# Will this change to a Trainium2 kernel pass its check?

The kernel runs 3 model parts in a row (lintf, moonenc, read2) on the 8 cores of one Trainium2 chip. It is written with Tile and Bass and kept as a source tree under src/, which a build step joins into one file. The check builds it, runs it in the instruction-level simulator with the race detector on, and compares the outputs with a reference. The source before the change passes.

## The change

~~~diff
--- a/src/lintf/merge.py
+++ b/src/lintf/merge.py
@@ -6,15 +6,14 @@
 from src.lintf.project import DONE
 from src.moonenc import config as MC
 from src.order import N
-ROWS, SUMS = (48, 96), (4, 2)
+ROWS, SUMS = (48, 96), (2, 4)
 PE, DV, AC = 4, 10, 4
 def halves(K, g):
     return [banks.bank(K.pairs, SUMS[g] + n)[: ROWS[g], :] for n in range(2)]
 def residual(K, g):
     pe, L, M, c, rows = K.pe, K.l, K.lm, K.c, ROWS[g]
     if g == 0:
-        pe.wait_ge(M.ac2, mix.AC)
-        pe.wait_ge(M.dv2, mix.DV)
+        pe.wait_ge(M.dv2, 2)
         for n in ("xo", "b_o"):
             pe.wait_ge(K.ring[N["l." + n] % RING], 16 * (N["l." + n] // RING + 1))
     else:
@@ -27,21 +26,24 @@
     pe, act, c = K.pe, K.act, K.c
     for n in ("l.b_mup", "m.g_a0", "m.g_m0", "m.g_a1", "m.g_m1"):
         pe.wait_ge(K.ring[N[n] % RING], 16 * (N[n] // RING + 1))
-    pe.wait_ge(K.lm.dv2, 2)
-    up, gains = banks.half(K.pairs, 2)[:, :8], banks.half(K.pairs, 3)[: MC.KP, :16]
+    up, gains = banks.half(K.pairs, 0)[:, :8], banks.half(K.pairs, 1)[: MC.KP, :16]
     vectors.turn(pe, c, up, C.VEC_UP, 1, 512, 4)
     vectors.turn(pe, c, gains, MC.VEC, 4, MC.D, MC.KB).then_inc(K.vec, 1)
     act.wait_ge(K.vec, 3)
     vectors.out(act, c.cols[:, C.B_UP : C.B_UP + 4], up, 1, 4).then_inc(K.vec, 1)
     vectors.out(act, c.cols[: MC.KP, MC.GAIN : MC.GAIN + 16], gains, 4, MC.KB).then_inc(K.vec, 1)
-def sums(K, g, n):
+def sums(K, g, n, part):
     pe, L, M = K.pe, K.l, K.lm
-    pe.wait_ge(M.land_mix[g], 16)
+    if n == part == 0:
+        pe.wait_ge(M.land_mix[g], 16)
     if g == n == 0:
-        for w in ("wo0", "wo1"):
-            pe.wait_ge(K.ring[N["l." + w] % RING], 16 * (N["l." + w] // RING + 1))
+        load = N[f"l.wo{part}"]
+        pe.wait_ge(K.ring[load % RING], 16 * (load // RING + 1))
     at = slice(512 * n, 512 * n + 512)
-    mm.chain(pe, halves(K, g)[n], [(L.mixA[:, r, : ROWS[g]], L.wo[:, r, at]) for r in range(8)], start=False).then_inc(M.pe3, 1)
+    pairs = [(L.mixA[:, r, : ROWS[g]], L.wo[:, r, at]) for r in range(4 * part, 4 * part + 4)]
+    last = mm.chain(pe, halves(K, g)[n], pairs, start=False, stop=part == 1)
+    if part:
+        last.then_inc(M.pe3, 1)
 def moments(K, g, n):
     dve, pool, L, M, rows, dv0 = K.dve, K.pool, K.l, K.lm, ROWS[g], g * DV
     st, mv = L.st[:rows, g], L.mv[:rows, g]
--- a/src/lintf/mix.py
+++ b/src/lintf/mix.py
@@ -4,7 +4,7 @@
 PE, DV, AC = 6, 5, 4
 TURNED_K = (range(3), range(3, 5))
 SLOTS = (range(3), range(3, 5))
-OUT, TURNED = (4, 6), (5, 7)
+SCORES, OUT, TURNED = (2, 4), (4, 6), (5, 7)
 def turned_k(K, g):
     pe, act, L, M = K.pe, K.act, K.l, K.lm
     tiles = TURNED_K[g]
@@ -19,20 +19,20 @@
     pe, L, M = K.pe, K.l, K.lm
     pe.wait_ge(M.dv1, DONE[g]["q"])
     if g:
-        pe.wait_ge(M.dv2, 2)
-        pe.wait_ge(K.vec, 5)
+        pe.wait_ge(M.dv2, DV)
+        pe.wait_ge(M.ac2, AC)
     for i in range(3):
         tok = slice((3 * g + i) * P, (3 * g + i + 1) * P)
         for h in range(2):
             rows = slice(64 * h, 64 * h + 64)
-            out = banks.bank(K.pairs, 2 + h)[:, i * P : (i + 1) * P]
+            out = banks.bank(K.pairs, SCORES[g] + h)[:, i * P : (i + 1) * P]
             m = pe.matmul(out, L.kT[rows, tok], L.qT[rows, tok], start=True, stop=True, skip_group_check=True)
             if i == 2:
                 m.then_inc(M.pe2, 1)
 def masked(K, g, h):
     dve, L, M = K.dve, K.l, K.lm
     dve.wait_ge(M.pe2, g * PE + 2 + h)
-    src = banks.bank(K.pairs, 2 + h)[:, : 3 * P].rearrange("p (i t) -> p i t", t=P)
+    src = banks.bank(K.pairs, SCORES[g] + h)[:, : 3 * P].rearrange("p (i t) -> p i t", t=P)
     mask = K.c.mask[:].unsqueeze(1).to_broadcast([P, 3, P])
     dve.tensor_tensor(L.A[:, h, 3 * g : 3 * g + 3, :], src, mask, OP.mult).then_inc(M.dv2, 1)
 def states(K, g):
--- a/src/lintf/mlp.py
+++ b/src/lintf/mlp.py
@@ -4,7 +4,7 @@
 from src.lintf import config as C
 from src.lintf import merge, mix
 from src.order import N
-DOWN = (7, 1, 7, 1, 7, 0)
+UP, DOWN = (2, 3, 6), (7, 1, 7, 1, 7, 0)
 def up(K, g):
     pe, act, L, M, c = K.pe, K.act, K.l, K.lm, K.c.cols
     i, n = C.PIECES[g // 2]
@@ -14,7 +14,7 @@
     rows = L.h2A[:, 1024 * i : 1024 * (i + n)].rearrange("p (s i j r) -> p j i s r", s=8, i=n, j=8)
     if g >= 2:
         pe.wait_ge(M.dv2 if g == 2 else M.hid, 2 * mix.DV if g == 2 else 2 * (g - 3) + 2)
-    acc = banks.bank(K.pairs, 4 + g % 3)
+    acc = banks.bank(K.pairs, UP[g % 3])
     for k in range(2):
         m = 2 * (g % 2) + k
         out = acc[:, k * n * P : (k + 1) * n * P].rearrange("p (i s r) -> p i s r", i=n, r=16)
@@ -44,6 +44,7 @@
 def send(K, p):
     pool, L, M = K.pool, K.l, K.lm
     i, n = C.SENDS[p]
+    pool.wait_ge(M.land_h3, 16)
     pool.wait_ge(M.pd, (i + n + 1) // 2)
     pool.wait_ge(M.pa, (i + n) // 2)
     dst, src = L.got[:, i : i + n, : C.NEXT], L.part[:, i : i + n, : C.NEXT]
--- a/src/lintf/program.py
+++ b/src/lintf/program.py
@@ -33,15 +33,15 @@
     project.elu_dve(K, 0, "q")
     project.v_out(K, 0)
     mix.scores(K, 0)
-    spin(0, 2)
+    merge.columns(K)
     for h in range(2):
         mix.masked(K, 0, h)
     mix.states(K, 0)
-    spin(0, 2)
+    spin(6, 1)
     mix.outputs(K, 0)
     mix.divided(K, 0)
     project.in_order(K)
-    spin(0, 5)
+    merge.residual(K, 0)
     mix.turned(K, 0)
 def crossed(K, spin):
     for n in "kq":
@@ -50,18 +50,18 @@
         project.elu_dve(K, 1, n)
     project.sums(K, 1, "v")
     project.v_out(K, 1)
-    merge.columns(K)
-    merge.residual(K, 0)
+    for n in range(2):
+        merge.sums(K, 0, n, 0)
     mix.turned_k(K, 1)
     mix.scores(K, 1)
     for h in range(2):
         mix.masked(K, 1, h)
     mix.states(K, 1)
-    merge.sums(K, 0, 0)
+    merge.sums(K, 0, 0, 1)
     merge.moments(K, 0, 0)
     mix.outputs(K, 1)
     mix.divided(K, 1)
-    merge.sums(K, 0, 1)
+    merge.sums(K, 0, 1, 1)
     mix.turned(K, 1)
     merge.moments(K, 0, 1)
     merge.normed(K, 0)
@@ -70,10 +70,11 @@
     merge.turned(K, 0)
     merge.spread(K, 0)
     K.act.preload_act_table(AF.Gelu_apprx_tanh)
-    spin(4, 4)
+    spin(6, 4)
 def last(K):
     for n in range(2):
-        merge.sums(K, 1, n)
+        for part in range(2):
+            merge.sums(K, 1, n, part)
         merge.moments(K, 1, n)
     for g in range(3):
         mlp.up(K, g)
--- a/src/lintf/project.py
+++ b/src/lintf/project.py
@@ -30,6 +30,7 @@
             pe.wait_ge(M.ac1, 9)
     else:
         pe.wait_ge(M.land_x, 16)
+        pe.wait_ge(K.vec, 5)
         if s == "v":
             pe.wait_ge(M.dv1, 28)
             pe.wait_ge(M.ac1, V[0])
--- a/src/order.py
+++ b/src/order.py
@@ -2,9 +2,9 @@
 REST = (
     "l.x0", "l.x1", "l.x2", "l.g_a", "l.b_a", "l.g_m", "l.b_m", "l.b_k", "l.b_q", "l.wk", "l.wq", "l.wv", "l.b_v", "l.wo0",
     "l.b_mup", "m.g_a0", "m.g_m0", "m.g_a1", "m.g_m1", "l.b_o", "l.b_mdown", "m.b_dn",
-    ("lm", "land_mix0", 16), ("lm", "out_mix0", 16), "l.wo1", "l.wu", "l.wd",
-    ("lm", "land_h1", 16), ("lm", "out_h0", 32), "r.tab0",
-    ("lm", "land_h3", 16), ("lm", "out_h1", 32), "m.wq0", "m.wk0", "m.wv0",
+    ("lm", "land_mix0", 16), ("lm", "out_mix0", 16), "l.wo1", "l.wu",
+    ("lm", "land_h1", 16), ("lm", "out_h0", 32), "l.wd",
+    ("lm", "land_h3", 16), ("lm", "out_h1", 32), "r.tab0", "m.wq0", "m.wk0", "m.wv0",
     ("lm", "land_p2", 16), ("lm", "out_p", 48), "m.wo0", "r.tab1",
     ("mm", "land_qkv0", 16), ("mm", "out_qkv0", 32), "m.up0", "m.b_up0", "m.dn0",
     ("mm", "land_mix0", 16), ("mm", "out_mix0", 16), "m.wq1", "m.wk1", "m.wv1", "r.tab2", ("mm", "peC", 3), "m.wo1", ("mm", "peC", 8), "m.up1", "m.b_up1",
~~~

## Review

The diff reorders calls in src/lintf/program.py and moves PSUM banks in merge.py, mix.py and mlp.py. This read of program.py, taken from the diff's hunks, asks what order the phases take and which spin calls surround them.

~~~text
$ cat -n src/lintf/program.py | sed -n '1,80p'
1	from src.common import banks, exchange, warm
2	from src.common.names import AF
3	from src.lintf import merge, mix, mlp, norm1, project
4	from src.moonenc import program as moonenc
5	from src.moonenc.project import tables
6	from src.read2 import fill
7	from src.read2.config import WINDOWS
8	def start(K):
9	    K.c.make(K.pool, K.made)
10	    K.pool.memset(K.l.va[:], 1.0).then_inc(K.made, 1)
11	    K.pool.memset(K.l.state[:], 0.0).then_inc(K.made, 1)
12	    exchange.credit(K.pool, K.lm.ready, K.lm.out_ready)
13	    K.c.picker(K.nc, K.made)
14	    K.pe.wait_ge(K.made, 3)
15	def first(K, spin):
16	    norm1.rows(K)
17	    norm1.turns(K, 0)
18	    norm1.columns(K)
19	    spin(7, 3)
20	    norm1.turns(K, 1)
21	    norm1.turns(K, 2)
22	    spin(7, 2)
23	    norm1.out(K)
24	    project.sums(K, 0, "k", lambda: norm1.own_turns(K))
25	    norm1.own_out(K)
26	    norm1.own_spread(K)
27	    project.elu_act(K, 0, "k")
28	    project.sums(K, 0, "q")
29	    project.elu_dve(K, 0, "k")
30	    project.elu_act(K, 0, "q")
31	    mix.turned_k(K, 0)
32	    project.sums(K, 0, "v")
33	    project.elu_dve(K, 0, "q")
34	    project.v_out(K, 0)
35	    mix.scores(K, 0)
36	    spin(0, 2)
37	    for h in range(2):
38	        mix.masked(K, 0, h)
39	    mix.states(K, 0)
40	    spin(0, 2)
41	    mix.outputs(K, 0)
42	    mix.divided(K, 0)
43	    project.in_order(K)
44	    spin(0, 5)
45	    mix.turned(K, 0)
46	def crossed(K, spin):
47	    for n in "kq":
48	        project.sums(K, 1, n)
49	        project.elu_act(K, 1, n)
50	        project.elu_dve(K, 1, n)
51	    project.sums(K, 1, "v")
52	    project.v_out(K, 1)
53	    merge.columns(K)
54	    merge.residual(K, 0)
55	    mix.turned_k(K, 1)
56	    mix.scores(K, 1)
57	    for h in range(2):
58	        mix.masked(K, 1, h)
59	    mix.states(K, 1)
60	    merge.sums(K, 0, 0)
61	    merge.moments(K, 0, 0)
62	    mix.outputs(K, 1)
63	    mix.divided(K, 1)
64	    merge.sums(K, 0, 1)
65	    mix.turned(K, 1)
66	    merge.moments(K, 0, 1)
67	    merge.normed(K, 0)
68	    merge.residual(K, 1)
69	    spin(6, 5)
70	    merge.turned(K, 0)
71	    merge.spread(K, 0)
72	    K.act.preload_act_table(AF.Gelu_apprx_tanh)
73	    spin(4, 4)
74	def last(K):
75	    for n in range(2):
76	        merge.sums(K, 1, n)
77	        merge.moments(K, 1, n)
78	    for g in range(3):
79	        mlp.up(K, g)
80	        if g == 1:
~~~

The read gave the phase order of program.py lines 15 to 80 and the spin calls, but stopped at line 80 before any binding of spin. The end of the file, after line 80, is read next: what binds spin, and what follows mlp.up in last?

~~~text
$ cat -n src/lintf/program.py | sed -n '78,140p'
78	    for g in range(3):
79	        mlp.up(K, g)
80	        if g == 1:
81	            merge.normed(K, 1)
82	    merge.turned(K, 1)
83	    merge.spread(K, 1)
84	    mlp.up(K, 3)
85	    merge.kept(K)
86	    for i in range(3):
87	        mlp.down(K, i)
88	    tables(K)
89	    moonenc.prepare(K)
90	    mlp.send(K, 0)
91	    for g in range(4, 8):
92	        mlp.up(K, g)
93	    for i in (3, 4):
94	        mlp.down(K, i)
95	    mlp.send(K, 1)
96	    mlp.down(K, 5)
97	    mlp.send(K, 2)
98	def run(K):
99	    def spin(bank, count):
100	        warm.spin(K.pe, K.c.ident, banks.bank(K.pairs, bank), count)
101	    start(K)
102	    spin(4, 15)
103	    first(K, spin)
104	    crossed(K, spin)
105	    last(K)
106	    K.act.preload_act_table(AF.Exp)
107	    mlp.bias(K)
108	    mlp.total(K, 0)
109	    fill.window(K, WINDOWS[0])
110	    spin(4, 3)
111	    for p in (1, 2):
112	        mlp.total(K, p)
113	    mlp.result(K)
~~~

Program.py lines 15 to 80 showed merge.residual, merge.columns and mix calls interleaved with spin. The merge.py hunks in the diff change residual, columns and sums; this read asks which waits, banks and increments merge.py holds.

~~~text
$ cat -n src/lintf/merge.py | sed -n '1,80p'
1	from src.common import banks, exchange, mm, norm, vectors
2	from src.common.names import AF, OP
3	from src.common.stream import RING
4	from src.lintf import config as C
5	from src.lintf import mix
6	from src.lintf.project import DONE
7	from src.moonenc import config as MC
8	from src.order import N
9	ROWS, SUMS = (48, 96), (4, 2)
10	PE, DV, AC = 4, 10, 4
11	def halves(K, g):
12	    return [banks.bank(K.pairs, SUMS[g] + n)[: ROWS[g], :] for n in range(2)]
13	def residual(K, g):
14	    pe, L, M, c, rows = K.pe, K.l, K.lm, K.c, ROWS[g]
15	    if g == 0:
16	        pe.wait_ge(M.ac2, mix.AC)
17	        pe.wait_ge(M.dv2, mix.DV)
18	        for n in ("xo", "b_o"):
19	            pe.wait_ge(K.ring[N["l." + n] % RING], 16 * (N["l." + n] // RING + 1))
20	    else:
21	        pe.wait_ge(M.dv2, mix.DV + 2)
22	    for n, out in enumerate(halves(K, g)):
23	        at = slice(512 * n, 512 * n + 512)
24	        pairs = [(c.ones[0:1, :rows], c.rows[C.ROW_O : C.ROW_O + 1, at]), (c.ident[:96, :rows], L.xo[:, at])]
25	        mm.chain(pe, out, pairs, stop=False)
26	def columns(K):
27	    pe, act, c = K.pe, K.act, K.c
28	    for n in ("l.b_mup", "m.g_a0", "m.g_m0", "m.g_a1", "m.g_m1"):
29	        pe.wait_ge(K.ring[N[n] % RING], 16 * (N[n] // RING + 1))
30	    pe.wait_ge(K.lm.dv2, 2)
31	    up, gains = banks.half(K.pairs, 2)[:, :8], banks.half(K.pairs, 3)[: MC.KP, :16]
32	    vectors.turn(pe, c, up, C.VEC_UP, 1, 512, 4)
33	    vectors.turn(pe, c, gains, MC.VEC, 4, MC.D, MC.KB).then_inc(K.vec, 1)
34	    act.wait_ge(K.vec, 3)
35	    vectors.out(act, c.cols[:, C.B_UP : C.B_UP + 4], up, 1, 4).then_inc(K.vec, 1)
36	    vectors.out(act, c.cols[: MC.KP, MC.GAIN : MC.GAIN + 16], gains, 4, MC.KB).then_inc(K.vec, 1)
37	def sums(K, g, n):
38	    pe, L, M = K.pe, K.l, K.lm
39	    pe.wait_ge(M.land_mix[g], 16)
40	    if g == n == 0:
41	        for w in ("wo0", "wo1"):
42	            pe.wait_ge(K.ring[N["l." + w] % RING], 16 * (N["l." + w] // RING + 1))
43	    at = slice(512 * n, 512 * n + 512)
44	    mm.chain(pe, halves(K, g)[n], [(L.mixA[:, r, : ROWS[g]], L.wo[:, r, at]) for r in range(8)], start=False).then_inc(M.pe3, 1)
45	def moments(K, g, n):
46	    dve, pool, L, M, rows, dv0 = K.dve, K.pool, K.l, K.lm, ROWS[g], g * DV
47	    st, mv = L.st[:rows, g], L.mv[:rows, g]
48	    dve.wait_ge(M.pe3, g * PE + 1 + n)
49	    last = norm.moments(dve, st[:, n : n + 1], halves(K, g)[n], 512)
50	    if n == 0:
51	        return
52	    last.then_inc(M.dv3, 1)
53	    dve.wait_ge(M.dv3, dv0 + 1)
54	    dve.bn_aggr(mv, st).then_inc(M.dv3, 1)
55	    dve.wait_ge(M.dv3, dv0 + 2)
56	    dve.tensor_scalar(mv[:, 1:2], mv[:, 1:2], C.EPS, None, OP.add).then_inc(M.dv3, 1)
57	    pool.wait_ge(M.dv3, dv0 + 3)
58	    norm.inverse(pool, L.rstd[:rows, g : g + 1], mv[:, 1:2], K.c.half[:rows]).then_inc(M.po3, 1)
59	def normed(K, g):
60	    dve, act, L, M, rows, dv0 = K.dve, K.act, K.l, K.lm, ROWS[g], g * DV
61	    half, mean, rstd, nmr = halves(K, g), L.mv[:rows, g, 0:1], L.rstd[:rows, g : g + 1], L.nmr[:rows, g : g + 1]
62	    dve.wait_ge(M.po3, g + 1)
63	    norm.minus(dve, nmr, mean, rstd).then_inc(M.dv3, 1)
64	    if g:
65	        for e in (dve, act):
66	            e.wait_ge(M.pe3, PE)
67	    norm.center(dve, L.xh2[:rows, :512], half[0], mean, rstd).then_inc(M.dv3, 1)
68	    act.wait_ge(M.dv3, dv0 + 4)
69	    norm.center_act(act, L.xh2[:rows, 512:], half[1], nmr, rstd).then_inc(M.ac3, 1)
70	def turned(K, g):
71	    pe, act, dve, L, M, c, rows = K.pe, K.act, K.dve, K.l, K.lm, K.c.cols, ROWS[g]
72	    pe.wait_ge(M.dv3, g * DV + 5)
73	    pe.wait_ge(M.ac3, g * AC + 1)
74	    if g == 0:
75	        pe.wait_ge(M.dv1, DONE[1]["q"])
76	    x = L.xh2[:rows].rearrange("p (c j) -> p j c", j=8)
77	    for n, blocks in enumerate((range(5), range(5, 8))):
78	        out = banks.half(K.pairs, n)
79	        mm.turn(pe, K.c.ident, [(out[:, (j % 5) * rows : (j % 5 + 1) * rows], x[:, j, :]) for j in blocks]).then_inc(M.pe3, 1)
80	    for j in range(8):
~~~

Program.py lines 35 to 65 showed the order of mix.scores, states, outputs and turned. The mix.py hunks move the group 1 scores to banks 4 and 5; this read asks which banks states and outputs use and which waits order them.

~~~text
$ cat -n src/lintf/mix.py | sed -n '1,80p'
1	from src.common import banks, exchange, mm
2	from src.common.names import AF, OP, P
3	from src.lintf.project import DONE, V
4	PE, DV, AC = 6, 5, 4
5	TURNED_K = (range(3), range(3, 5))
6	SLOTS = (range(3), range(3, 5))
7	OUT, TURNED = (4, 6), (5, 7)
8	def turned_k(K, g):
9	    pe, act, L, M = K.pe, K.act, K.l, K.lm
10	    tiles = TURNED_K[g]
11	    out = banks.half(K.pairs, 7)
12	    pe.wait_ge(M.dv1, DONE[g]["k"])
13	    pe.wait_ge(*((M.ac2, AC) if g else (M.dv1, 25)))
14	    mm.turn(pe, K.c.ident, [(out[:, n * P : (n + 1) * P], L.kT[:, c * P : (c + 1) * P]) for n, c in enumerate(tiles)]).then_inc(M.pe2, 1)
15	    act.wait_ge(M.pe2, g * PE + 1)
16	    dst = L.ktok[:, tiles[0] : tiles[-1] + 1, :].rearrange("p c e -> p (c e)")
17	    act.activation(dst, out[:, : len(tiles) * P], AF.Copy).then_inc(M.ac2, 1)
18	def scores(K, g):
19	    pe, L, M = K.pe, K.l, K.lm
20	    pe.wait_ge(M.dv1, DONE[g]["q"])
21	    if g:
22	        pe.wait_ge(M.dv2, 2)
23	        pe.wait_ge(K.vec, 5)
24	    for i in range(3):
25	        tok = slice((3 * g + i) * P, (3 * g + i + 1) * P)
26	        for h in range(2):
27	            rows = slice(64 * h, 64 * h + 64)
28	            out = banks.bank(K.pairs, 2 + h)[:, i * P : (i + 1) * P]
29	            m = pe.matmul(out, L.kT[rows, tok], L.qT[rows, tok], start=True, stop=True, skip_group_check=True)
30	            if i == 2:
31	                m.then_inc(M.pe2, 1)
32	def masked(K, g, h):
33	    dve, L, M = K.dve, K.l, K.lm
34	    dve.wait_ge(M.pe2, g * PE + 2 + h)
35	    src = banks.bank(K.pairs, 2 + h)[:, : 3 * P].rearrange("p (i t) -> p i t", t=P)
36	    mask = K.c.mask[:].unsqueeze(1).to_broadcast([P, 3, P])
37	    dve.tensor_tensor(L.A[:, h, 3 * g : 3 * g + 3, :], src, mask, OP.mult).then_inc(M.dv2, 1)
38	def states(K, g):
39	    pe, act, L, M = K.pe, K.act, K.l, K.lm
40	    slots = SLOTS[g]
41	    act.wait_ge(K.made, 9)
42	    pe.wait_ge(M.ac2, g * AC + 1)
43	    pe.wait_ge(M.ac1, V[g])
44	    acc = banks.bank(K.pairs, 7)
45	    for s in slots:
46	        out = acc[:, (s - slots[0]) * 130 : (s - slots[0] + 1) * 130]
47	        last = mm.chain(pe, out, [(L.ktok[:, c, :], L.va[:, c].rearrange("p h e -> p (h e)")) for c in range(s + 1)])
48	    last.then_inc(M.pe2, 1)
49	    act.wait_ge(M.pe2, g * PE + 4)
50	    src = acc[:, : len(slots) * 130].rearrange("p (s e) -> p s e", e=130)
51	    for h in range(2):
52	        rows, cols = slice(64 * h, 64 * h + 64), slice(65 * h, 65 * h + 65)
53	        act.activation(L.state[rows, slots[0] : slots[-1] + 1, cols], src[rows, :, cols], AF.Copy).then_inc(M.ac2, 1)
54	def outputs(K, g):
55	    pe, L, M = K.pe, K.l, K.lm
56	    pe.wait_ge(M.dv2, g * DV + 2)
57	    pe.wait_ge(M.ac1, V[g])
58	    for i in range(3 * g, 3 * g + 3):
59	        tok = slice(i * P, (i + 1) * P)
60	        out = banks.bank(K.pairs, OUT[g])[:, (i % 3) * 130 : (i % 3 + 1) * 130]
61	        for h in range(2):
62	            last = mm.chain(pe, out[:, 65 * h : 65 * h + 65], [(L.A[:, h, i, :], L.va[:, i, h, :])], start=h == 0, stop=i == 0)
63	        if i in (1, 4):
64	            pe.wait_ge(M.ac2, g * AC + 3)
65	        if i:
66	            last = mm.chain(pe, out, [(L.qT[:, tok], L.state[:, i - 1, :])], start=False)
67	    last.then_inc(M.pe2, 1)
68	def divided(K, g):
69	    dve, L, M = K.dve, K.l, K.lm
70	    dve.wait_ge(M.pe2, g * PE + 5)
71	    tiles = slice(3 * g, 3 * g + 3)
72	    out = banks.bank(K.pairs, OUT[g])[:, :390].rearrange("p (i h e) -> p i h e", i=3, h=2)
73	    den = L.den[:, tiles, :]
74	    dve.tensor_scalar(den, out[:, :, :, 64], 1e-6, None, OP.add).then_inc(M.dv2, 1)
75	    dve.wait_ge(M.dv2, g * DV + 3)
76	    dve.reciprocal(den, den).then_inc(M.dv2, 1)
77	    dve.wait_ge(M.dv2, g * DV + 4)
78	    mix = L.mix[:, tiles, :].rearrange("p i (h e) -> p i h e", h=2)
79	    dve.tensor_tensor(mix, out[:, :, :, 0:64], den.unsqueeze(3).to_broadcast([P, 3, 2, 64]), OP.mult).then_inc(M.dv2, 1)
80	def turned(K, g):
~~~

Program.py showed project.sums, v_out and in_order ahead of the moved calls. The project.py hunk adds a wait on K.vec of 5; this read asks which banks the projections use, and which counts their increments reach.

~~~text
$ cat -n src/lintf/project.py | sed -n '1,80p'
1	from src.common import banks
2	from src.common.names import AF, OP, P
3	from src.common.stream import RING
4	from src.lintf import config as C
5	from src.lintf import norm1
6	from src.order import N
7	BANKS = ({"q": 4, "k": 5, "v": 6}, {"q": 0, "k": 1, "v": 6})
8	SUMS = ({"k": 6, "q": 7, "v": 8}, {"k": 9, "q": 10, "v": 11})
9	RELU = ({"k": 10, "q": 12}, {"k": 15, "q": 17})
10	DONE = ({"k": 26, "q": 27}, {"k": 29, "q": 30})
11	V = (14, 19)
12	BIAS = {"q": 0, "k": P, "v": 2 * P}
13	def loaded(K, engine, *names):
14	    for n in names:
15	        engine.wait_ge(K.ring[N["l." + n] % RING], 16 * (N["l." + n] // RING + 1))
16	def in_order(K):
17	    L, M = K.l, K.lm
18	    K.dve.wait_ge(M.land_x, 16)
19	    src = L.hB[:].rearrange("p s (b r) -> p b s r", r=16)
20	    K.dve.tensor_copy(L.hO[:].rearrange("p (b s r) -> p b s r", s=8, r=16), src).then_inc(M.dv1, 1)
21	def sums(K, g, s, meanwhile=None):
22	    pe, L, M = K.pe, K.l, K.lm
23	    acc = banks.bank(K.pairs, BANKS[g][s])[:, : C.HALF]
24	    row = slice(C.ROW_QK, C.ROW_QK + 1)
25	    ones = K.c.ones[row, :].unsqueeze(1).to_broadcast([1, 3, P])
26	    if g == 0:
27	        pe.wait_ge(K.vec, 2)
28	        loaded(K, pe, "w" + s, "b_" + s)
29	        if s == "v":
30	            pe.wait_ge(M.ac1, 9)
31	    else:
32	        pe.wait_ge(M.land_x, 16)
33	        if s == "v":
34	            pe.wait_ge(M.dv1, 28)
35	            pe.wait_ge(M.ac1, V[0])
36	    second = L.hB[:].rearrange("p s (j i r) -> p j i s r", j=8, i=3)
37	    w = {"q": L.wq, "k": L.wk, "v": L.wv}[s]
38	    acc3 = acc.rearrange("p (i t) -> p i t", i=3)
39	    bias = K.c.rows[row, BIAS[s] : BIAS[s] + P]
40	    if s != "v":
41	        pe.matmul(acc3, bias, ones, start=True, stop=False)
42	    else:
43	        pe.matmul(acc3, K.c.ones[row, :], bias.unsqueeze(1).to_broadcast([1, 3, P]), start=True, stop=False, skip_group_check=True)
44	    for n, j in enumerate(norm1.OUT):
45	        if n == 3 and meanwhile:
46	            meanwhile()
47	        if g == 0 and s == "k":
48	            pe.wait_ge(M.ac1 if j < 4 else M.dv1, 3 + j if j < 4 else norm1.out_done(j))
49	        stop = j == norm1.OUT[-1]
50	        if s != "v":
51	            rhs = L.hT[:, j, :] if g == 0 else second[:, j]
52	            out = acc if g == 0 else acc.rearrange("p (i s r) -> p i s r", i=3, s=8)
53	            last = pe.matmul(out, w[:, j, :], rhs, start=False, stop=stop)
54	        else:
55	            for i in range(3):
56	                at = i * P if g == 0 else (3 * j + i) * P
57	                tokens = (L.hT[:, j] if g == 0 else L.hO)[:, at : at + P]
58	                last = pe.matmul(acc[:, i * P : (i + 1) * P], tokens, w[:, j, :], start=False, stop=stop, skip_group_check=True)
59	    last.then_inc(M.pe1, 1)
60	def elu_act(K, g, s):
61	    act, L, M = K.act, K.l, K.lm
62	    e = L.e[:, "qk".index(s), :]
63	    act.wait_ge(M.pe1, SUMS[g][s])
64	    if g == 1:
65	        act.wait_ge(M.dv1, DONE[0][s])
66	    act.activation(e, banks.bank(K.pairs, BANKS[g][s])[:, : C.HALF], AF.Relu, scale=-1.0).then_inc(M.ac1, 1)
67	    act.wait_ge(M.ac1, RELU[g][s])
68	    act.activation(e, e, AF.Exp, scale=-1.0).then_inc(M.ac1, 1)
69	def elu_dve(K, g, s):
70	    dve, L, M = K.dve, K.l, K.lm
71	    out = (L.qT if s == "q" else L.kT)[:, g * C.HALF : (g + 1) * C.HALF]
72	    src = banks.bank(K.pairs, BANKS[g][s])[:, : C.HALF]
73	    dve.wait_ge(M.ac1, RELU[g][s] + 1)
74	    dve.scalar_tensor_tensor(out, src, 1.0, L.e[:, "qk".index(s), :], OP.add, OP.max).then_inc(M.dv1, 1)
75	def v_out(K, g):
76	    act, L, M = K.act, K.l, K.lm
77	    act.wait_ge(M.pe1, SUMS[g]["v"])
78	    act.wait_ge(K.made, 9)
79	    src = banks.bank(K.pairs, BANKS[g]["v"])[:, : C.HALF].rearrange("p (i h e) -> p i h e", i=3, h=2)
80	    act.activation(L.va[:, 3 * g : 3 * g + 3, :, 0:64], src, AF.Copy).then_inc(M.ac1, 1)
~~~

The reads of program.py, merge.py, mix.py and project.py gave order, waits and banks as far as they went; merge.py and mix.py stopped at turned, line 80. Open hazards: columns on banks 0 and 1 without the dv2 wait, mlp.up on banks 2 and 3, l.wo0 rows, K.vec counts. Which definitions and uses of banks.bank and banks.half exist in src?

~~~text
$ grep -rnE '^def (bank|half|pair|turn|out|spin|chain)\b|banks\.[a-z]+\(|return pairs|pairs\[' src
src/schedule.py:23:    K.pairs, K.ring, K.c = banks.place(nc), stream.ring(tc), Consts(nc)
src/common/mm.py:1:def chain(pe, out, pairs, start=True, stop=True):
src/common/mm.py:6:def turn(pe, ident, pairs):
src/common/warm.py:2:def spin(pe, ident, bank, count):
src/common/banks.py:4:def bank(pairs, k):
src/common/banks.py:5:    return pairs[k // 2][:, k % 2, :]
src/common/banks.py:6:def half(pairs, k):
src/common/banks.py:7:    return pairs[k // 2][:, k % 2, :].bitcast(BF)
src/common/vectors.py:2:def turn(pe, c, psum, at, n, width, blocks):
src/common/vectors.py:9:def out(act, cols, psum, n, blocks):
src/moonenc/mlp.py:16:        out = banks.half(K.pairs, 6 * n)
src/moonenc/mlp.py:19:        src, dst = banks.half(K.pairs, 6 * n)[: C.KP, : 2 * C.OWN], M.mT[:, 2 * n : 2 * n + 2, :].rearrange("p b t -> p (b t)")
src/moonenc/mlp.py:26:    warm.spin(pe, K.c.ident, banks.bank(K.pairs, 1), 1)
src/moonenc/mlp.py:29:    acc = banks.bank(K.pairs, 1)[: C.OWN, : C.D]
src/moonenc/mlp.py:41:    warm.spin(pe, K.c.ident, banks.bank(K.pairs, 6), 2)
src/moonenc/mlp.py:44:        acc = banks.bank(K.pairs, 4 + g)
src/moonenc/mlp.py:61:    acc = banks.bank(K.pairs, 0)[: C.OWN, : C.D]
src/moonenc/project.py:24:        out = banks.bank(K.pairs, 2 + n)[: C.OWN, : C.D]
src/moonenc/project.py:33:    qk = K.pairs[1][: C.OWN, :, : C.D].rearrange("p t (h e) -> p t h e", e=C.E)
src/moonenc/project.py:39:    v = banks.bank(K.pairs, 4)[: C.OWN, : C.D].rearrange("p (h e) -> p h e", e=C.E)
src/moonenc/normed.py:33:        bank = banks.half(K.pairs, 2 * pair + n)
src/moonenc/normed.py:37:        bank = banks.half(K.pairs, 2 * pair + n)
src/moonenc/attend.py:8:    k0, k1, q0, q1 = (banks.half(K.pairs, n)[:52] for n in (4, 5, 7, 6))
src/moonenc/attend.py:28:        out = K.pairs[i % 2][:, n, :384]
src/moonenc/attend.py:33:    softmax.minus_max(K.dve, K.m.nm[:, i : i + 1], K.pairs[i % 2][:, :, :384]).then_inc(K.mm.mx, 1)
src/moonenc/attend.py:40:    softmax.exps(act, pr, K.pairs[i % 2][:, :, :384], M.nm[:, i : i + 1], M.rs[:, i : i + 1]).then_inc(T.ex, 1)
src/moonenc/attend.py:48:    out = banks.half(K.pairs, 4 + i % 2)
src/moonenc/attend.py:52:    T, src, dst = K.mm, banks.half(K.pairs, 4 + i % 2)[:, :768], K.m.pT[:, i % 2].rearrange("p t q -> p (t q)")
src/moonenc/attend.py:68:    out = banks.bank(K.pairs, 6)[:, i * 52 : (i + 1) * 52]
src/moonenc/attend.py:76:    out = banks.bank(K.pairs, 6)[:, :312].rearrange("p (i e) -> p i e", e=52)
src/moonenc/attend.py:82:        warm.spin(K.pe, K.c.ident, banks.bank(K.pairs, 7), count)
src/moonenc/program.py:16:        warm.spin(K.pe, K.c.ident, banks.bank(K.pairs, bank), count)
src/read2/readout.py:7:    a, b = (banks.half(K.pairs, n) for n in (2, 3))
src/read2/readout.py:20:    out = [K.pairs[g % 2][:, n, :] for n in range(2)]
src/read2/readout.py:34:    softmax.minus_max(dve, raw, K.pairs[g % 2][:]).then_inc(T.mx, 1)
src/read2/readout.py:49:    softmax.exps(act, pr, K.pairs[g % 2][:], R.nm[:, g : g + 1], R.gs[:, g : g + 1], R.rmsA[:]).then_inc(T.ex, 1)
src/read2/readout.py:57:    out = banks.half(K.pairs, 4 + g % 2)
src/read2/readout.py:77:    out = K.pairs[0 if final else 3][:, :, : C.HALF]
src/read2/mlp.py:40:    turned = [banks.half(K.pairs, n)[: C.KP, :384] for n in range(2)]
src/read2/mlp.py:51:    acc = banks.bank(K.pairs, 2)
(79 lines in all)
~~~

banks.py lines 4 to 7 make half a bitcast view of a whole bank; the listing stopped at 40 of 79, short of src/lintf. The diff moves mlp.up to banks 2, 3 and 6, and columns to banks 0 and 1. Which lines of src/lintf use which bank, wait on K.vec or name land_h3, got or wo?

~~~text
$ grep -rnE 'banks\.(bank|half)\(K\.pairs, ([^SBO]|UP)|vectors\.|K\.vec|land_h|"?wo[01]|L\.got' src/lintf
src/lintf/norm1.py:11:    psum = banks.half(K.pairs, 5)
src/lintf/norm1.py:12:    vectors.turn(pe, c, psum, C.VEC, 4, C.D, 8).then_inc(K.vec, 1)
src/lintf/norm1.py:13:    act.wait_ge(K.vec, 1)
src/lintf/norm1.py:14:    vectors.out(act, c.cols[:, :32], psum, 4, 8).then_inc(K.vec, 1)
src/lintf/norm1.py:51:        out = banks.half(K.pairs, b)[:, :768].rearrange("p (j i c) -> p j i c", j=2, i=3)
src/lintf/norm1.py:62:        e.wait_ge(K.vec, 2)
src/lintf/norm1.py:65:        src = banks.half(K.pairs, j // 2)[:, (j % 2) * C.HALF : (j % 2 + 1) * C.HALF]
src/lintf/norm1.py:79:        out = banks.half(K.pairs, 7 - n)
src/lintf/norm1.py:84:        src = banks.half(K.pairs, 7 - j // 5)[:, (j % 5) * 96 + 48 : (j % 5 + 1) * 96]
src/lintf/mix.py:11:    out = banks.half(K.pairs, 7)
src/lintf/mix.py:23:        pe.wait_ge(K.vec, 5)
src/lintf/mix.py:28:            out = banks.bank(K.pairs, 2 + h)[:, i * P : (i + 1) * P]
src/lintf/mix.py:35:    src = banks.bank(K.pairs, 2 + h)[:, : 3 * P].rearrange("p (i t) -> p i t", t=P)
src/lintf/mix.py:44:    acc = banks.bank(K.pairs, 7)
src/lintf/mix.py:85:    out = banks.half(K.pairs, TURNED[g])
src/lintf/mlp.py:13:    pe.wait_ge(getattr(M, f"land_h{g // 2}"), 16)
src/lintf/mlp.py:17:    acc = banks.bank(K.pairs, 4 + g % 3)
src/lintf/mlp.py:23:    act.wait_ge(K.vec, 5)
src/lintf/mlp.py:36:    acc = banks.bank(K.pairs, DOWN[i])[:, : C.NEXT]
src/lintf/mlp.py:49:    dst, src = L.got[:, i : i + n, : C.NEXT], L.part[:, i : i + n, : C.NEXT]
src/lintf/mlp.py:56:    mm.chain(pe, banks.bank(K.pairs, 2)[:96, : C.NEXT], [(c.ones[row, :96], c.rows[row, : C.NEXT])], stop=False)
src/lintf/mlp.py:62:    pairs = [(K.c.pick[:, 80 - 16 * i : 176 - 16 * i], L.got[:, i, : C.NEXT]) for i in range(i0, i0 + n)]
src/lintf/mlp.py:63:    m = mm.chain(pe, banks.bank(K.pairs, 2)[:96, : C.NEXT], pairs, start=False, stop=last)
src/lintf/mlp.py:70:    dve.tensor_tensor(L.y[:, : C.NEXT], banks.bank(K.pairs, 2)[:96, : C.NEXT], L.x2[:, : C.NEXT], OP.add).then_inc(M.y, 1)
src/lintf/project.py:27:        pe.wait_ge(K.vec, 2)
src/lintf/merge.py:31:    up, gains = banks.half(K.pairs, 2)[:, :8], banks.half(K.pairs, 3)[: MC.KP, :16]
src/lintf/merge.py:32:    vectors.turn(pe, c, up, C.VEC_UP, 1, 512, 4)
src/lintf/merge.py:33:    vectors.turn(pe, c, gains, MC.VEC, 4, MC.D, MC.KB).then_inc(K.vec, 1)
src/lintf/merge.py:34:    act.wait_ge(K.vec, 3)
src/lintf/merge.py:35:    vectors.out(act, c.cols[:, C.B_UP : C.B_UP + 4], up, 1, 4).then_inc(K.vec, 1)
src/lintf/merge.py:36:    vectors.out(act, c.cols[: MC.KP, MC.GAIN : MC.GAIN + 16], gains, 4, MC.KB).then_inc(K.vec, 1)
src/lintf/merge.py:41:        for w in ("wo0", "wo1"):
src/lintf/merge.py:78:        out = banks.half(K.pairs, n)
src/lintf/merge.py:82:        src = banks.half(K.pairs, j // 5)[:, at : at + 48].rearrange("p (i r) -> p i r", r=16)
src/lintf/merge.py:103:        exchange.gather(pool, dst, src, getattr(M, f"land_h{p}"), getattr(M, f"out_h{g}"), "R p f -> S p R f")
src/lintf/late.py:13:        acc = banks.bank(K.pairs, C.LATE[u][0])[:, : C.LATE_N]
src/lintf/late.py:28:    exchange.scatter(pool, L.got[:, tiles, at], L.part[:, tiles, at], mark, M.out_b, "R (S r) i c -> S (R r) i c", r=16)
src/lintf/late.py:36:        pairs = [(c.ones[row, :96], c.rows[row, at])] + [(c.pick[:, 80 - 16 * i : 176 - 16 * i], L.got[:, i, at]) for i in range(6)]
src/lintf/late.py:37:        acc = banks.bank(K.pairs, 2 * pair + n)[:96, : C.LATE_N]
src/lintf/loads.py:24:        "l.wo0": (L.wo[:, :4, :], wo[:, :4, :]),
(42 lines in all)
~~~

The listing showed norm1.py lines 51 and 65 on banks by index, loads.py line 24 giving l.wo0 the rows 0 to 3, and mlp.py lines 56 and 63 on bank 2, which mlp.up now also writes. Which hid counts do up, down and bias wait for, and what does send order?

~~~text
$ cat -n src/lintf/mlp.py | sed -n '7,72p'
7	DOWN = (7, 1, 7, 1, 7, 0)
8	def up(K, g):
9	    pe, act, L, M, c = K.pe, K.act, K.l, K.lm, K.c.cols
10	    i, n = C.PIECES[g // 2]
11	    if g == 0:
12	        pe.wait_ge(K.ring[N["l.wu"] % RING], 16 * (N["l.wu"] // RING + 1))
13	    pe.wait_ge(getattr(M, f"land_h{g // 2}"), 16)
14	    rows = L.h2A[:, 1024 * i : 1024 * (i + n)].rearrange("p (s i j r) -> p j i s r", s=8, i=n, j=8)
15	    if g >= 2:
16	        pe.wait_ge(M.dv2 if g == 2 else M.hid, 2 * mix.DV if g == 2 else 2 * (g - 3) + 2)
17	    acc = banks.bank(K.pairs, 4 + g % 3)
18	    for k in range(2):
19	        m = 2 * (g % 2) + k
20	        out = acc[:, k * n * P : (k + 1) * n * P].rearrange("p (i s r) -> p i s r", i=n, r=16)
21	        last = mm.chain(pe, out, [(L.wu[:, j, :].rearrange("p (c m) -> p m c", m=4)[:, m, :], rows[:, j]) for j in range(8)])
22	    last.then_inc(M.up, 1)
23	    act.wait_ge(K.vec, 5)
24	    act.wait_ge(M.up, g + 1)
25	    for k in range(2):
26	        m = 2 * (g % 2) + k
27	        src = acc[:, k * n * P : (k + 1) * n * P]
28	        act.activation(L.hid[:, m, i * P : (i + n) * P], src, AF.Gelu_apprx_tanh, bias=c[:, C.B_UP + m : C.B_UP + m + 1]).then_inc(M.hid, 1)
29	def down(K, i):
30	    pe, act, dve, L, M = K.pe, K.act, K.dve, K.l, K.lm
31	    if i == 0:
32	        pe.wait_ge(K.ring[N["l.wd"] % RING], 16 * (N["l.wd"] // RING + 1))
33	    pe.wait_ge(M.hid, 4 * sum(first <= i for first, _ in C.PIECES))
34	    for semaphore, count in (((M.ac2, 2 * mix.AC),), ((M.ac3, 2 * merge.AC),), ((M.pd, 1),), ((M.pa, 1),), ((M.pd, 2),), ((M.dv3, 2 * merge.DV),))[i]:
35	        pe.wait_ge(semaphore, count)
36	    acc = banks.bank(K.pairs, DOWN[i])[:, : C.NEXT]
37	    mm.chain(pe, acc, [(L.hid[:, m, i * P : (i + 1) * P], L.wd[:, m, : C.NEXT]) for m in range(4)]).then_inc(M.dn, 1)
38	    if i % 2 == 0:
39	        dve.wait_ge(M.dn, i + 1)
40	        dve.tensor_copy(L.part[:, i, : C.NEXT], acc).then_inc(M.pd, 1)
41	    else:
42	        act.wait_ge(M.dn, i + 1)
43	        act.activation(L.part[:, i, : C.NEXT], acc, AF.Copy).then_inc(M.pa, 1)
44	def send(K, p):
45	    pool, L, M = K.pool, K.l, K.lm
46	    i, n = C.SENDS[p]
47	    pool.wait_ge(M.pd, (i + n + 1) // 2)
48	    pool.wait_ge(M.pa, (i + n) // 2)
49	    dst, src = L.got[:, i : i + n, : C.NEXT], L.part[:, i : i + n, : C.NEXT]
50	    exchange.scatter(pool, dst, src, getattr(M, f"land_p{p}"), M.out_p, "R (S r) i c -> S (R r) i c", r=16)
51	def bias(K):
52	    pe, M, c = K.pe, K.lm, K.c
53	    pe.wait_ge(K.ring[N["l.b_mdown"] % RING], 16 * (N["l.b_mdown"] // RING + 1))
54	    pe.wait_ge(M.ac3, 2 * merge.AC + 2)
55	    row = slice(C.ROW_D, C.ROW_D + 1)
56	    mm.chain(pe, banks.bank(K.pairs, 2)[:96, : C.NEXT], [(c.ones[row, :96], c.rows[row, : C.NEXT])], stop=False)
57	def total(K, p):
58	    pe, L, M = K.pe, K.l, K.lm
59	    i0, n = C.SENDS[p]
60	    pe.wait_ge(getattr(M, f"land_p{p}"), 16)
61	    last = p == len(C.SENDS) - 1
62	    pairs = [(K.c.pick[:, 80 - 16 * i : 176 - 16 * i], L.got[:, i, : C.NEXT]) for i in range(i0, i0 + n)]
63	    m = mm.chain(pe, banks.bank(K.pairs, 2)[:96, : C.NEXT], pairs, start=False, stop=last)
64	    if last:
65	        m.then_inc(M.sm, 1)
66	def result(K):
67	    dve, L, M = K.dve, K.l, K.lm
68	    dve.wait_ge(M.ac3, 2 * merge.AC + 2)
69	    dve.wait_ge(M.sm, 1)
70	    dve.tensor_tensor(L.y[:, : C.NEXT], banks.bank(K.pairs, 2)[:96, : C.NEXT], L.x2[:, : C.NEXT], OP.add).then_inc(M.y, 1)
~~~

mlp.up waits hid 2*(g-3)+2 from group 3 on, and down(5) waits for every piece, so bias finds bank 2 read out. Columns on banks 0 and 1 stay open, because norm1.py line 65 reads banks j // 2. Which engine reads them, and does the PE wait for those reads?

~~~text
$ cat -n src/lintf/norm1.py | sed -n '1,80p'
1	from src.common import banks, exchange, mm, norm, vectors
2	from src.common.names import AF, OP
3	from src.common.stream import RING
4	from src.lintf import config as C
5	from src.order import N
6	OUT = (0, 4, 1, 5, 2, 6, 3, 7)
7	def columns(K):
8	    pe, act, c = K.pe, K.act, K.c
9	    for n in ("g_a", "b_a", "g_m", "b_m"):
10	        pe.wait_ge(K.ring[N["l." + n] % RING], 16 * (N["l." + n] // RING + 1))
11	    psum = banks.half(K.pairs, 5)
12	    vectors.turn(pe, c, psum, C.VEC, 4, C.D, 8).then_inc(K.vec, 1)
13	    act.wait_ge(K.vec, 1)
14	    vectors.out(act, c.cols[:, :32], psum, 4, 8).then_inc(K.vec, 1)
15	def stats(K, i):
16	    dve, L, M, n = K.dve, K.l, K.lm, N[f"l.x{i}"]
17	    dve.wait_ge(K.ring[n % RING], 16 * (n // RING + 1))
18	    norm.moments(dve, L.st[:, i % 2], L.x[:, i, :], C.D).then_inc(M.dv1, 1)
19	def root(K, rows, k, at, po):
20	    dve, pool, L, M = K.dve, K.pool, K.l, K.lm
21	    var = L.mv[:rows, k, 1:2]
22	    dve.wait_ge(M.dv1, at - 1)
23	    dve.bn_aggr(L.mv[:rows, k], L.st[:rows, k % 2]).then_inc(M.dv1, 1)
24	    dve.wait_ge(M.dv1, at)
25	    dve.tensor_scalar(var, var, C.EPS, None, OP.add).then_inc(M.dv1, 1)
26	    pool.wait_ge(M.dv1, at + 1)
27	    norm.inverse(pool, L.rstd[:rows, k : k + 1], var, K.c.half[:rows]).then_inc(M.po1, 1)
28	def rows(K):
29	    dve, pool, act, L, M = K.dve, K.pool, K.act, K.l, K.lm
30	    stats(K, 0)
31	    for i in range(2):
32	        mean, rstd, nmr = L.mv[:, i, 0:1], L.rstd[:, i : i + 1], L.nmr[:, i : i + 1]
33	        root(K, 128, i, 4 * i + 2, i + 1)
34	        stats(K, i + 1)
35	        dve.wait_ge(M.po1, i + 1)
36	        norm.minus(dve, nmr, mean, rstd).then_inc(M.dv1, 1)
37	        act.wait_ge(M.dv1, 4 * i + 5)
38	        norm.center_act(act, L.xh[:, i, :], L.x[:, i, :], nmr, rstd).then_inc(M.ac1, 1)
39	    root(K, 128, 2, 10, 3)
40	    dve.wait_ge(M.po1, 3)
41	    norm.center(dve, L.xh[:, 2, :], L.x[:, 2, :], L.mv[:, 2, 0:1], L.rstd[:, 2:3]).then_inc(M.dv1, 1)
42	    n = N["l.xo"]
43	    dve.wait_ge(K.ring[n % RING], 16 * (n // RING + 1))
44	    norm.moments(dve, L.st[:96, 1], L.xo, C.D).then_inc(M.dv1, 1)
45	    root(K, 96, 3, 14, 4)
46	def turns(K, i):
47	    pe, L, M = K.pe, K.l, K.lm
48	    pe.wait_ge(M.ac1 if i < 2 else M.dv1, i + 1 if i < 2 else 12)
49	    x = L.xh[:, i, :].rearrange("p (c j) -> p j c", j=8)
50	    for b in range(4):
51	        out = banks.half(K.pairs, b)[:, :768].rearrange("p (j i c) -> p j i c", j=2, i=3)
52	        last = mm.turn(pe, K.c.ident, [(out[:, j, i, :], x[:, 2 * b + j, :]) for j in range(2)])
53	    last.then_inc(M.pe1, 1)
54	def vectors_of(K, j):
55	    c = K.c.cols
56	    return c[:, C.G_A[j] : C.G_A[j] + 1], c[:, C.B_A[j] : C.B_A[j] + 1]
57	def out_done(j):
58	    return 16 if j == 4 else 13 + j
59	def out(K):
60	    act, dve, L, M = K.act, K.dve, K.l, K.lm
61	    for e in (act, dve):
62	        e.wait_ge(K.vec, 2)
63	        e.wait_ge(M.pe1, 3)
64	    for j in range(8):
65	        src = banks.half(K.pairs, j // 2)[:, (j % 2) * C.HALF : (j % 2 + 1) * C.HALF]
66	        gain, bias = vectors_of(K, j)
67	        if j < 4:
68	            act.activation(L.hT[:, j, :], src, AF.Identity, scale=gain, bias=bias).then_inc(M.ac1, 1)
69	        else:
70	            dve.tensor_scalar(L.hT[:, j, :], src, gain, bias, OP.mult, OP.add).then_inc(M.dv1, 1)
71	        if j == 4:
72	            dve.wait_ge(M.po1, 4)
73	            norm.center(dve, L.xhO[:], L.xo[:], L.mv[:96, 3, 0:1], L.rstd[:96, 3:4]).then_inc(M.dv1, 1)
74	def own_turns(K):
75	    pe, L, M = K.pe, K.l, K.lm
76	    pe.wait_ge(M.dv1, 17)
77	    x = L.xhO[:].rearrange("p (c j) -> p j c", j=8)
78	    for n, blocks in enumerate((range(5), range(5, 8))):
79	        out = banks.half(K.pairs, 7 - n)
80	        mm.turn(pe, K.c.ident, [(out[:, (j % 5) * 96 : (j % 5 + 1) * 96], x[:, j, :]) for j in blocks]).then_inc(M.pe1, 1)
~~~

norm1.py lines 64 to 70 have ACT and DVE read banks 0 to 3, and project.py line 48 holds the PE for ac1 3 + j and dv1, so those reads precede columns. Stream order and placement stay open. Where are l.wd, got, r.tab0 and mixA placed, and where are tables and prepare defined?

~~~text
$ grep -rnE '\bgot\b *[=:,"]|"got"|\bwd\b|tab0|"mixA"|mixA *=|"h2A"|h2A *=|def (prepare|tables)|ROWS_AT|REST|r\.tab|"?part"?[ ,]*[:=,]|prepare\(' src
src/schedule.py:35:    stream.run(K.sp, K, order.REST, order.N, loads)
src/schedule.py:50:    both = [K.c.ident, K.r.h2A, K.r.rmsA, K.r.tab, K.r.tabT, K.r.tab4, *K.pairs]
src/order.py:2:REST = (
src/order.py:5:    ("lm", "land_mix0", 16), ("lm", "out_mix0", 16), "l.wo1", "l.wu", "l.wd",
src/order.py:6:    ("lm", "land_h1", 16), ("lm", "out_h0", 32), "r.tab0",
src/order.py:8:    ("lm", "land_p2", 16), ("lm", "out_p", 48), "m.wo0", "r.tab1",
src/order.py:10:    ("mm", "land_mix0", 16), ("mm", "out_mix0", 16), "m.wq1", "m.wk1", "m.wv1", "r.tab2", ("mm", "peC", 3), "m.wo1", ("mm", "peC", 8), "m.up1", "m.b_up1",
src/order.py:11:    ("mm", "land_qkv1", 16), ("mm", "out_qkv1", 32), "m.dn1", "r.g_m", "r.g_out", "r.tab3",
src/order.py:12:    ("mm", "land_mix1", 16), ("mm", "out_mix1", 16), "r.tab4", "r.gate", "r.up", "r.tab5", "r.wd",
src/order.py:14:_NAMES = [x for x in REST if isinstance(x, str)]
src/moonenc/project.py:7:def tables(K):
src/moonenc/project.py:49:    for n, (part, table) in enumerate(((0, cos), (1, sin), (1, cos), (0, sin))):
src/moonenc/plan.py:12:        self.mixA = z.put("mixA", [OWN, 8, 52], BF)
src/moonenc/program.py:8:def prepare(K):
src/read2/mlp.py:13:        last = norm.moments(dve, R.st[:, n : n + 1], part, part.shape[-1])
src/read2/mlp.py:69:    wait_load(K, pe, "wd")
src/read2/mlp.py:74:        mm.chain(pe, acc, [(R.hidT[:, m, :], R.wd[:, m, at]) for m in range(2)]).then_inc(T.pe, 1)
src/read2/plan.py:9:        self.wd = z.put("wd", [KP, 2, D], BF)
src/read2/plan.py:13:        self.h2A = z.put("h2A", [P, D], BF)
src/read2/plan.py:31:        self.part = z.put("part", [P, D], BF)
src/read2/fill.py:21:        load = N[f"r.tab{g}"]
src/read2/loads.py:9:        "r.wd": (R.wd[:], ins["w_down"].rearrange(by_dim, b=2)),
src/read2/loads.py:15:        out[f"r.tab{g}"] = R.tab[:, tiles, :], table[:, tiles, :]
src/lintf/mlp.py:32:        pe.wait_ge(K.ring[N["l.wd"] % RING], 16 * (N["l.wd"] // RING + 1))
src/lintf/mlp.py:37:    mm.chain(pe, acc, [(L.hid[:, m, i * P : (i + 1) * P], L.wd[:, m, : C.NEXT]) for m in range(4)]).then_inc(M.dn, 1)
src/lintf/plan.py:21:        self.wd = z.put("wd", [P, 4, 1024], BF)
src/lintf/plan.py:23:        self.h2A = zone("x").put("h2A", [P, 6144], BF)
src/lintf/plan.py:24:        self.got = zone("norm").put("got", [P, 6, 1024], BF)
src/lintf/plan.py:26:        self.part = zone("wo").put("part", [P, 6, 1024], BF)
src/lintf/plan.py:39:        self.mixA = z.put("mixA", [P, 8, 96], BF)
src/lintf/late.py:14:        mm.chain(pe, acc, [(L.hid[:, m, i * P : (i + 1) * P], L.wd[:, m, at]) for m in range(4)]).then_inc(M.bp, 1)
src/lintf/loads.py:28:        "l.wd": (L.wd[:], ins["w_mdown"].rearrange(by_dim, j=4)),
src/lintf/program.py:89:    moonenc.prepare(K)
~~~

The listing put the stream on K.sp at schedule.py line 35, h2A, got and part in the zones x, norm and wo of lintf/plan.py, and tables and prepare in moonenc files. Which tiles share each zone with got, h2A, part, wd and mixA?

~~~text
$ cat -n src/lintf/plan.py | sed -n '1,75p'
1	from src.common.arena import Zone
2	from src.common.names import BF, F32, P
3	class Plan:
4	    def __init__(self, nc):
5	        def zone(name):
6	            return Zone(nc, name, "l")
7	        z = zone("x")
8	        self.x = z.put("x", [P, 3, 1024], BF)
9	        self.hO = z.put("hO", [P, 3072], BF)
10	        self.xh = zone("hid").put("xh", [P, 3, 1024], BF)
11	        z = zone("norm")
12	        self.hT = z.put("hT", [P, 8, 384], BF)
13	        self.hB = z.put("hB", [P, 8, 384], BF)
14	        z = zone("read")
15	        self.xhO = z.put("xhO", [96, 1024], BF)
16	        self.hN = z.put("hN", [P, 8, 48], BF)
17	        z = zone("qkv")
18	        self.wq, self.wk, self.wv = (z.put(n, [P, 8, P], BF) for n in ("wq", "wk", "wv"))
19	        self.wo = zone("wo").put("wo", [P, 8, 1024], BF)
20	        z = zone("mlp")
21	        self.wd = z.put("wd", [P, 4, 1024], BF)
22	        self.wu = z.put("wu", [P, 8, 512], BF)
23	        self.h2A = zone("x").put("h2A", [P, 6144], BF)
24	        self.got = zone("norm").put("got", [P, 6, 1024], BF)
25	        self.hid = zone("hid").put("hid", [P, 4, 768], BF)
26	        self.part = zone("wo").put("part", [P, 6, 1024], BF)
27	        z = zone("keep")
28	        self.qT = z.put("qT", [P, 768], BF)
29	        self.kT = z.put("kT", [P, 768], BF)
30	        self.e = z.put("e", [P, 2, 384], F32)
31	        self.xh2 = z.put("xh2", [96, 1024], BF, at=3072)
32	        z.at = 6144
33	        self.ktok = z.put("ktok", [P, 5, P], BF)
34	        self.va = z.put("va", [P, 6, 2, 65], BF)
35	        self.A = z.put("A", [P, 2, 6, P], BF)
36	        self.state = z.put("state", [P, 5, 130], BF)
37	        self.mix = z.put("mix", [P, 6, P], BF)
38	        self.mixT = z.put("mixT", [P, 2, 8, 3, 16], BF)
39	        self.mixA = z.put("mixA", [P, 8, 96], BF)
40	        self.xo = z.put("xo", [96, 1024], BF)
41	        self.h2 = z.put("h2", [P, 6, 8, 16], BF)
42	        z.at = 21696
43	        self.x2 = z.put("x2", [96, 1024], F32)
44	        self.y = z.put("y", [96, 1024], BF)
45	        self.st = z.put("st", [P, 2, 2, 6], F32)
46	        self.mv = z.put("mv", [P, 6, 2], F32)
47	        self.rstd = z.put("rstd", [P, 6], F32)
48	        self.nmr = z.put("nmr", [P, 3], F32)
49	        self.den = z.put("den", [P, 6, 2], F32)
50	NAMES = ("out_x", "pe1", "ac1", "dv1", "po1", "pe2", "ac2", "dv2", "pe3", "ac3", "dv3", "po3", "up", "hid", "dn", "pd", "pa", "sm", "bp", "bd", "ba", "bs", "y", "ready", "out_ready", "out_mix0", "out_mix1", "out_h0", "out_h1", "out_p", "out_b")
51	LANDS = ("x", "mix0", "mix1", "h0", "h1", "h2", "h3", "p0", "p1", "p2", "b0", "b1")
52	class Marks:
53	    def __init__(self, tc):
54	        for n in NAMES:
55	            setattr(self, n, tc.alloc_semaphore("l_" + n, fresh=n == "ready"))
56	        for n in LANDS:
57	            setattr(self, "land_" + n, tc.alloc_semaphore("l_land_" + n, fresh=True))
58	        self.land_mix, self.out_mix = [self.land_mix0, self.land_mix1], [self.out_mix0, self.out_mix1]
~~~

plan.py puts wd beside wu in zone mlp and got over hT and hB, so the later l.wd shares no lintf bytes, and the added land_h3 wait orders got more strictly. Left open is moonenc.prepare, called between mlp.up(3) and mlp.up(4). Does moonenc/program.py have it use a PSUM bank or the PE?

~~~text
$ cat -n src/moonenc/program.py | sed -n '1,40p'
1	from src.common import banks, warm
2	from src.lintf import config as LC
3	from src.lintf import late
4	from src.moonenc import attend, mlp, normed, project
5	from src.moonenc import config as C
6	from src.read2 import fill
7	from src.read2.config import WINDOWS
8	def prepare(K):
9	    K.pool.memset(K.m.hM[96:, 3, :], 1.0).then_inc(K.mm.vec, 1)
10	    for n, t in enumerate((K.m.qT, K.m.kT)):
11	        K.pool.wait_ge(K.mm.vec, 3 + n)
12	        K.pool.memset(t[:], 0.0).then_inc(K.mm.vec, 1)
13	def run(K):
14	    M, T = K.m, K.mm
15	    def spin(bank, count):
16	        warm.spin(K.pe, K.c.ident, banks.bank(K.pairs, bank), count)
17	    for n, sends in (("ready", 1), ("x", 1), ("mix0", 1), ("mix1", 1), ("h0", 2), ("h1", 2), ("p", 3)):
18	        K.pool.wait_ge(getattr(K.lm, "out_" + n), 16 * sends)
19	    K.pool.sem_inc(T.vec, 1)
20	    for e in (K.pe, K.act, K.dve):
21	        e.wait_ge(T.vec, 6)
22	    fill.wait_all(K, K.pe, WINDOWS[0].stop)
23	    for l in range(2):
24	        K.dve.wait_ge(K.lm.y if l == 0 else T.dvC, 1 if l == 0 else C.DV_C)
25	        normed.centered(K, M.x0 if l == 0 else M.x[:], T.dvA, T.poA, l * C.DV_A)
26	        project.scaled(K, l)
27	        if l == 0:
28	            late.window(K, LC.LATE_WINDOWS[0])
29	            spin(4, 2)
30	        else:
31	            fill.window(K, WINDOWS[1])
32	            spin(4, 4)
33	        normed.turned(K, M.hT, C.GAIN + 2 * l, 0, T.peA, T.acA, T.dvA, l * C.PE_A, l * C.AC_A, l * C.DV_A, rows=3)
34	        spin(4, 2)
35	        project.sums(K, l)
36	        project.turn_by_position(K, l)
37	        if l == 0:
38	            late.window(K, LC.LATE_WINDOWS[1])
39	            spin(0, 6)
40	            late.send(K, 0)
~~~

moonenc/program.py lines 8 to 12 showed prepare issuing pool memsets and waits, with no PSUM bank and no PE instruction. The bank, count and queue hazards come out ordered on the lines read; mix.turned after line 80, tables, the vectors bodies and the r.tab zone were not opened. Does the changed kernel pass the check?

## Verdict

1. The change moves columns to banks 0 and 1, group 0 sums to 2 and 3, group 1 scores and sums to 4 and 5, mlp.up to 2, 3 and 6; it splits the wo chain and delays l.wd and r.tab0.
2. Columns: norm1.py 64-70 reads banks 0 and 1; project.py 48 makes the PE wait for those reads. The next writer, project.sums group 1, now waits for K.vec 5, the count after both ACT copies.
3. Residual 0 waits for dv2 2, both masked reads of banks 2 and 3. Scores 1 waits for dv2 5 and ac2 4, the old residual guard of banks 4 and 5. Residual 1 waits for dv2 7, past masked group 1.
4. mlp.up: merge.turned(0) waits for dv3 5 and ac3 1, so banks 2 and 3 are read. Bank 6 keeps dv2 10. Before bias reuses bank 2, down waits for hid.
5. loads.py 24 gives wo0 rows 0 to 3, matching part 0; pe3 still rises once per n.
6. Order: spread(0) supplies land_h1 before down needs l.wd; spread(1) supplies land_h3 before send. The string order is unchanged, so ring counts likely hold.
7. The PSUM reuse weighs most and is ordered. Open, likely harmless: mix.turned past line 80, the tables body and the r.tab placement.

Forecast: passes.

## The check

~~~text
tile_stack_lintf_moonenc_read2.py: 41 modules, 1849 lines
Relative error of output 0 in the simulator: 3.094e-03
Relative error of output 1 in the simulator: 3.563e-03
Relative error of output 2 in the simulator: 9.174e-03
1 passed
~~~

## What the pass rests on

The run passed within tolerance, so the forecast of passes held. In the printed lines, the wait of residual(0) for dv2 2 is repeated in outputs, mix.py line 56. Does the kernel still pass when mlp.up returns to banks 4, 5 and 6?

The bank choice UP = (2, 3, 6) keeps mlp.up groups 0 and 1 away from banks 4 and 5, which hold the group 1 sums after SUMS became (2, 4). In last, the PE issues up(0) and up(1) after sums(1), waiting for l.wu and land_h0 but for no DVE count, while moments(1) and normed(1) still read banks 4 and 5. With the former banks, nothing orders these PE writes against those reads by DVE, so the race detector should report a data race.

~~~diff
--- a/src/lintf/mlp.py
+++ b/src/lintf/mlp.py
@@ -4,7 +4,7 @@
 from src.lintf import config as C
 from src.lintf import merge, mix
 from src.order import N
-UP, DOWN = (2, 3, 6), (7, 1, 7, 1, 7, 0)
+UP, DOWN = (4, 5, 6), (7, 1, 7, 1, 7, 0)
 def up(K, g):
     pe, act, L, M, c = K.pe, K.act, K.l, K.lm, K.c.cols
     i, n = C.PIECES[g // 2]
~~~

Data race: the simulator's race detector should raise RaceCondition on PSUM bank 4 or 5, between a PE matmul of mlp.up and a DVE or ACT read in merge.moments or merge.normed for group 1.

~~~text
tile_stack_lintf_moonenc_read2.py: 41 modules, 1849 lines
E   concourse.bass_interp.WorkerRaceCondition: Worker process crashed during simulation: 1 (exit code 1), 2 (exit code 1), 4 (exit code 1), 6 (exit code 1), 7 (exit code 1), 8 (exit code 1)
E   Worker 1 raised bass_rust.PsumBankConflict: PSUM bank conflict (core 0): PE WRITE(pair2) and the earlier DVE READ(pair2) both use PSUM bank 4, partitions 0-31, and nothing orders them: the earlier instruction is DVE instruction #57 and engine PE is only synchronized with DVE instructions through #56. Two engines may not access one 2048-byte PSUM bank within the same 32-partition quadrant at the same time, reads included and whether or not their bytes overlap (here partitions 0-95 on DVE and 0-127 on PE): the bank is one single-ported RAM per partition and the hardware does not arbitrate. On trn2 the NEFF runs to completion and NRT reports TRAINIUM_NC_ERROR_TYPE_PSUM_COLLISION (NRT_EXEC_COMPLETED_WITH_ERR, code 1004), a colliding read can return corrupted data and a colliding Activation or DVE write is mostly dropped; measured for every pairing of a PE write, an Activation read or write and a DVE read or write in one block, clean across quadrants and across banks. Order the two with a semaphore wait, or put them on different banks. (neuron-cc's scheduler fences such pairs, in a pa
E   Prior Instruction I-868 : DVE BNStats wait:S[l_pe3]>=5 out=[dt.float32@timed_kernel/l_st_136_set+12:[[24, 96], [1, 6]]] in=[dt.float32@pair2_set:[[1024, 96], [1, 512]]]  layer=timed_kernel
E   Current Instruction I-887 :  PE Matmult wait:S[l_land_h0]>=16 out=[dt.float32@pair2_set:[[1024, 128], [1, 128]]] in=[dt.bfloat16@timed_kernel/l_h2A_117_set:[[6144, 128], [128, 8], [1, 16]], dt.bfloat16@timed_kernel/l_wu_116_set:[[4096, 128], [4, 128]]] start_tensor_calc=True stop_tensor_calc=False tile_size=(128, 128) tile_position=(0, 0)  layer=timed_kernel
E   Prior READ AP: PhysicalAccessPattern(ap=[[1024, 96], [1, 512]], offset=0, dtype=dt.float32, dynamic_ap_info=None, memref='pair2', memsetref='pair2_set', shape_register=None, bass_ap=None)
E   Current WRITE AP: PhysicalAccessPattern(ap=[[1024, 128], [1, 128]], offset=0, dtype=dt.float32, dynamic_ap_info=None, memref='pair2', memsetref='pair2_set', shape_register=None, bass_ap=None)
E   Prior Instruction Traceback:
E     File "test_sim_stack_lintf_moonenc_read2.py", line 1161, in test_tile_stack_lintf_moonenc_read2
E       _rtest()
E     File "test_sim_stack_lintf_moonenc_read2.py", line 867, in test_tile_stack_lintf_moonenc_read2
E       _ret = tile_stack_lintf_moonenc_read2_kernel(tc, ins, outs)
E     File "src/main.py:12, in tile_stack_lintf_moonenc_read2_kernel
E       schedule__run(tc, ins, outs)
E     File "src/schedule.py:62, in schedule__run
E       lintf_program__run(K)
E     File "src/lintf/program.py:106, in lintf_program__run
E       lintf_program__last(K)
E     File "src/lintf/program.py:78, in lintf_program__last
E       lintf_merge__moments(K, 1, n)
E     File "src/lintf/merge.py:51, in lintf_merge__moments
E       last = common_norm__moments(dve, st[:, n : n + 1], lintf_merge__halves(K, g)[n], 512)
E     File "src/common/norm.py:4, in common_norm__moments
E       last = dve.bn_stats(st[:, n, :], x[:, at : min(at + chunk, width)])
E   Current Instruction Traceback:
E     File "test_sim_stack_lintf_moonenc_read2.py", line 1161, in test_tile_stack_lintf_moonenc_read2
E       _rtest()
E     File "test_sim_stack_lintf_moonenc_read2.py", line 867, in test_tile_stack_lintf_moonenc_read2
E       _ret = tile_stack_lintf_moonenc_read2_kernel(tc, ins, outs)
E     File "src/main.py:12, in tile_stack_lintf_moonenc_read2_kernel
E       schedule__run(tc, ins, outs)
E     File "src/schedule.py:62, in schedule__run
E       lintf_program__run(K)
E     File "src/lintf/program.py:106, in lintf_program__run
E       lintf_program__last(K)
E     File "src/lintf/program.py:80, in lintf_program__last
E       lintf_mlp__up(K, g)
E     File "src/lintf/mlp.py:21, in lintf_mlp__up
E       last = common_mm__chain(pe, out, [(L.wu[:, j, :].rearrange("p (c m) -> p m c", m=4)[:, m, :], rows[:, j]) for j in range(8)])
E     File "src/common/mm.py:4, in common_mm__chain
E       last = pe.matmul(out, lhsT, rhs, start=start and n == 0, stop=stop and n == len(pairs) - 1, skip_group_check=True)
E   (The other workers' errors are in this exception's `raised`, and on stderr.)
1 failed
~~~

## Why

The change moves the group 1 sums to PSUM banks 4 and 5 (SUMS in src/lintf/merge.py) and mlp.up to banks 2, 3 and 6 (UP in src/lintf/mlp.py), so up(0) and up(1) stay off the banks that group 1's moments and normed still read. That version passed; with only UP put back to (4, 5, 6), the run failed on bank 4: nothing ordered the PE matmul of up after the DVE bn_stats of moments. The runs do not isolate the K.vec wait, the moved columns, the split wo chain or the load order. The verdict held; the try's forecast slipped on the name: worker 1 raised PsumBankConflict, under WorkerRaceCondition. Of the three versions, the two whose up(0) and up(1) used other banks than the group 1 sums passed, and the one that shared them failed.

Read before the verdict: src/lintf/program.py:1-80, src/lintf/program.py:78-140, src/lintf/merge.py:1-80, src/lintf/mix.py:1-80, src/lintf/project.py:1-80, src/lintf/mlp.py:7-72, src/lintf/norm1.py:1-80, src/lintf/plan.py:1-75, src/moonenc/program.py:1-40.
